# Will this change to a Trainium2 kernel pass its check?

The kernel runs 3 model parts in a row (t5enc, olmod, granited) on the 8 cores of one Trainium2 chip. It is written with Tile and Bass and kept as a source tree under src/, which a build step joins into one file. The check builds it, runs it in the instruction-level simulator with the race detector on, and compares the outputs with a reference. The source before the change passes.

## The change

~~~diff
--- a/src/common/handover.py
+++ b/src/common/handover.py
@@ -2,17 +2,24 @@
 from src.common.types import I32, OWN
 def columns_to_rows(exchange, rows, mine):
     exchange.gather(rows[:], mine[: rows.shape[0], :])
-def halves_to_columns(nc, out, banks, halves, n, ident):
-    flat, chunks, c = halves[:].rearrange("p r n -> p (r n)"), out.shape[1], 0
-    rows = 64 + n
-    both = ident[:rows, :].rearrange("p (a b) -> p a b", b=64)[:, :, :n]
-    for ps in banks:
-        m = ps.shape[1]
-        for i in range(m):
-            nc.tensor.matmul(ps[:, i], flat[:rows, c + i :: chunks], both, start=True, stop=True, skip_group_check=True)
-        nc.vector.tensor_copy(out[:64, c : c + m, :], ps[:, :, 0, :])
-        nc.scalar.copy(out[64:, c : c + m, :], ps[:, :, 1, :])
-        c += m
+def add_rows(nc, banks, rows, moves, start=False):
+    chunks = banks[0].shape[1]
+    for c in range(chunks):
+        for h, bank in enumerate(banks):
+            half = rows[:, 1024 * h + c : 1024 * (h + 1) : chunks]
+            kw = dict(start=start and c == 0, stop=False, skip_group_check=True)
+            nc.tensor.matmul(bank[64 * h : 64 * (h + 1), c, :], half, moves, **kw)
+def add_halves(nc, out, banks, halves, moves):
+    n, chunks = moves.shape[1], banks[0].shape[1]
+    for a in range(0, chunks, chunks // 2):
+        part = slice(a, a + chunks // 2)
+        for c in range(part.start, part.stop):
+            for h, bank in enumerate(banks):
+                rows = slice(64 * h, 64 * h + n)
+                kw = dict(start=False, stop=True, skip_group_check=True)
+                nc.tensor.matmul(bank[64 * h : 64 * (h + 1), c, :], halves[rows, c::chunks], moves[rows, :], **kw)
+        nc.vector.tensor_copy(out[:64, part, :], banks[0][:64, part, :])
+        nc.scalar.copy(out[64:, part, :], banks[1][64:, part, :])
 def own_of_halves(nc, out, halves, pid):
     flat, n = halves[:].rearrange("p r n -> p (r n)"), out.shape[0]
     nc.gpsimd.tensor_copy(out.bitcast(I32), flat[:n, bass.ds((pid % 4) * OWN, OWN)].bitcast(I32))
--- a/src/granited/config.py
+++ b/src/granited/config.py
@@ -7,7 +7,7 @@
 HID = 512
 KT_PITCH = 130
 EPS = 1e-5
-START, GATHERED = 4, 5
+START, GATHERED = 3, 5
 BATCHES = (2, 3, 3, 4, 1, 3, 2, 4, 1, 1, 0, 0)
 def input_shard_spec():
     columns, cache = (None, None, EVERY), (None, None, EVERY, None, None)
--- a/src/granited/residual.py
+++ b/src/granited/residual.py
@@ -1,14 +1,9 @@
 from src.common.exchange import halves
-from src.common.handover import halves_to_columns, own_of_halves
+from src.common.handover import own_of_halves
 from src.common.matmul import accumulate
 from src.common.transpose import columns, transposes
 from src.common.types import ALU, BF16, F32, OWN, P
-from src.granited.config import BATCH, KCH
-def transpose_input(k, halves):
-    xt = k.sb("xt_in", [P, KCH, BATCH], BF16)
-    banks = [k.ps("mm", [P // 2, KCH // 2, 2, BATCH], F32) for _ in range(2)]
-    halves_to_columns(k.nc, xt, banks, halves, BATCH, k.const["ident"])
-    return xt
+from src.granited.config import BATCH
 def own_slice(k, halves):
     own = k.sb("x_own", [64 + BATCH, OWN], BF16)
     own_of_halves(k.nc, own[:], halves, k.program.index())
--- a/src/granited/stages.py
+++ b/src/granited/stages.py
@@ -7,7 +7,7 @@
 from src.granited.mlp import down, gather_hidden, hidden
 from src.granited.norm import scaled_input
 from src.granited.oproj import gather_mix, project_out
-from src.granited.residual import add_and_gather, finish, own_slice, transpose_input, transpose_own
+from src.granited.residual import add_and_gather, finish, own_slice, transpose_own
 def prepare(k):
     build_constants(k)
     build_patterns(k)
@@ -15,6 +15,8 @@
     k.first_gain = gain_tile(k, "g_a", 0)
     k.own_half = k.sb("own_half", [64 + BATCH, BATCH], BF16)
     select_half(k.nc, k.own_half[:], k.const["ident"], k.program.index())
+def input_tile(k):
+    return k.sb("xt_in", [P, KCH, BATCH], BF16), k.mask
 def while_scattered(k):
     k.first_wkv = join_kv(k, k.w["wk", 0], k.w["wv", 0])
     key_blocks(k, k.w["kc", 0], ALL_BLOCKS[1::2], "first")
@@ -29,10 +31,8 @@
             k.landing[name, l] = k.sb(name, [P, *shape], BF16)
     k.landing["out", 0] = k.sb("out", [BATCH, D], BF16)
     k.exchange.open(list(k.landing.values()), sends=4 * LAYERS)
-def run(k, halves):
-    w = k.w
-    k.nc.scalar.preload_act_table(ACT.Sqrt)
-    xt, xr = transpose_input(k, halves), None
+def run(k, xt, halves):
+    w, xr = k.w, None
     own = own_slice(k, halves)
     for l in range(LAYERS):
         gain = gain_tile(k, "g_a", l) if l else k.first_gain
--- a/src/olmod/config.py
+++ b/src/olmod/config.py
@@ -20,7 +20,7 @@
 NR = NG // NT
 NEG = -(2.0**100)
 AHEAD = 2
-WARM_B, WARM_Z = 12, 4
+WARM_B = 4
 def input_shard_spec():
     cols, own, cache = (None, EVERY), (EVERY,), (None, EVERY, None, None)
     return {
--- a/src/olmod/mlp.py
+++ b/src/olmod/mlp.py
@@ -46,7 +46,7 @@
                 pipe.signal(copy(k.z_mine[:, at : at + 512], k.ps_z[n][q][64 * n : 64 * n + B, :]), "packed")
 def sum_partials(k):
     nc = k.nc
-    tiles, ps = column_halves(k)
+    tiles, ps = column_halves(k, "sum")
     with Pipeline(k, "sum_partials") as pipe:
         pipe.done("added", k.z_all, k.const["ident"])
         pipe.done("sum_packed", k.d_mine, k.gains, *k.junk, *tiles)
--- a/src/olmod/oproj.py
+++ b/src/olmod/oproj.py
@@ -28,13 +28,13 @@
     k.r_a = k.sb("r_a", [B, 1], F32)
     inverse_rms(k, k.r_a[:], ss[:])
     nc.vector.tensor_copy(k.a_all[:], values(k.b_all))
-    diag = k.sb("diag", [B, B], BF16)
-    nc.vector.tensor_scalar(diag[:], k.ident_f[:B, :B], k.r_a[:], None, ALU.mult)
+    k.diag = k.sb("diag", [B, B], BF16)
+    nc.vector.tensor_scalar(k.diag[:], k.ident_f[:B, :B], k.r_a[:], None, ALU.mult)
     k.x1t = k.sb("x1t", [P, DC, B], BF16)
     for half in range(2):
         part = range(DC // 2 * half, DC // 2 * (half + 1))
         for i, cols in enumerate(columns(rows, DC, part)):
-            accumulate(nc, k.ps_x1[half][:, i, :], [(cols, diag[:])], start=False, skip_group_check=True)
+            accumulate(nc, k.ps_x1[half][:, i, :], [(cols, k.diag[:])], start=False, skip_group_check=True)
         copier(nc, half)[1](k.x1t[:, part.start : part.stop, :], k.ps_x1[half][:])
 def first_residual_rows(k):
     k.nc.gpsimd.memset(k.x1n[32:64], 0.0)
--- a/src/olmod/output.py
+++ b/src/olmod/output.py
@@ -1,14 +1,24 @@
-from src.common.types import ALU, F32
-from src.olmod.config import B
+from src.common.handover import add_halves, add_rows
+from src.common.types import ALU, BF16, F32, P
+from src.olmod.config import B, DC, NL
 from src.olmod.rows import ROWS2, inverse_rms, sum_squares, values
-def second_residual(k):
-    nc = k.nc
-    parts = k.sb("ss_parts", [B, 2], F32)
-    for n in range(2):
-        sum_squares(k, parts[:, n : n + 1], k.d_all[64 * n : 64 * n + B])
-    for n in range(2):
-        nc.vector.tensor_tensor(k.ss_m[64 * n : 64 * n + B], parts[:, 0:1], parts[:, 1:2], ALU.add)
+def open_columns(k, n):
+    k.ps_x2 = [k.ps("x2", [P, DC, n], F32) for _ in range(2)]
+    add_rows(k.nc, k.ps_x2, k.x, k.const["ident"][:B, :n], start=True)
+    add_rows(k.nc, k.ps_x2, k.a_all[:].rearrange("b r n -> b (r n)"), k.diag[:, :n])
+def second_residual(k, xt, mask):
+    nc, n = k.nc, mask.shape[1]
+    parts = k.sb("ss_parts", [ROWS2, 1], F32)
+    sum_squares(k, parts[:], k.d_all)
+    halves = [parts[64 * h : 64 * h + B] for h in range(2)]
+    for h in range(2):
+        nc.vector.tensor_tensor(k.ss_m[64 * h : 64 * h + B], *halves, ALU.add)
     inverse_rms(k, k.ss_m[:], k.ss_m[:])
+    rows = k.sb("y_rows", [64 + n, 4, NL], BF16)
+    nc.vector.tensor_copy(rows[:], values(k.d_all)[: 64 + n])
+    moves = k.sb("y_moves", [64 + n, n], BF16)
+    nc.vector.tensor_scalar(moves[:], mask[: 64 + n], k.ss_m[: 64 + n], None, ALU.mult)
+    add_halves(nc, xt, k.ps_x2, rows[:].rearrange("p r n -> p (r n)"), moves)
     nc.vector.scalar_tensor_tensor(k.res[:ROWS2], values(k.d_all), k.ss_m[:], k.x1n[:ROWS2], ALU.mult, ALU.add)
 def store(k, queue):
     for n in range(2):
--- a/src/olmod/plan.py
+++ b/src/olmod/plan.py
@@ -20,11 +20,11 @@
     "down_f": place(B.at, PAGE, 2),
     "x1n": place(B.at + 2 * PAGE, PAGE),
     "res": place(B.at + 3 * PAGE, 2048),
+    "y_rows": place(B.at + 3 * PAGE + 2048, 2048),
     "sg": place(B.at + 4 * PAGE, PAGE),
     "xn": place(J.at, PAGE),
     "gains": place(S.end - 1024, 1024),
     "d_mine": place(E.at + 3072, 544),
-    "ss_all": place(E.at + 3072, 384),
     "e": place(N.at, 4352),
     "et": place(N.at + 4352, 3264),
     "x1t": place(N.at, 1536),
@@ -46,13 +46,15 @@
 PLACES |= pack(
     [(O.at, O.at + 3072), (S.at, S.end - 1024)],
     {
-        "xt": 1536, "sq": 384, "ss_mine": 384, "qkg": 768, "vn": 512, "ss_row": 32, "ss_junk": 384, "scales": 32, "mx": 32, "m": 32,
-        "nb": 32, "sums": 32, "den": 32, "diag_den": 384, "rden": 384, "mixt": 192, "ss_a": 32, "r_a": 32, "diag": 96,
+        "xt": 1536, "sq": 384, "ss_mine": 384, "ss_all": 384, "qkg": 768, "vn": 512, "ss_row": 32, "ss_junk": 384, "scales": 32, "mx": 32, "m": 32,
+        "nb": 32, "sums": 32, "den": 32, "diag_den": 384, "rden": 384, "mixt": 192, "ss_a": 32, "r_a": 32, "diag": 96, "y_moves": 64,
         "ss_parts": 32, "hid": (1024, 2),
     },
 )
 BANKS = {
     "tp": (7, 5, 6),
     "b": (0, 1, 2, 3, 4),
+    "sum": (2, 3),
+    "x2": (0, 1),
 }
 
--- a/src/olmod/rows.py
+++ b/src/olmod/rows.py
@@ -7,8 +7,8 @@
     return rows[:].bitcast(BF16)[:, :, :NL]
 def sum_squares(k, out, rows):
     k.nc.vector.tensor_reduce(out, rows[:, :, NL // 2 :], AX.XY, ALU.add)
-def column_halves(k):
-    tiles = [k.ps("b", [P, P], F32) for _ in range(2)]
+def column_halves(k, ring="b"):
+    tiles = [k.ps(ring, [P, P], F32) for _ in range(2)]
     return tiles, [t[64 * n : 64 * n + B, :] for n, t in enumerate(tiles)]
 def pack_half(k, n, ps, gains, mine):
     packed, cols = mine[:].bitcast(BF16), slice(P * (1 - n), P * (2 - n))
--- a/src/olmod/stages.py
+++ b/src/olmod/stages.py
@@ -4,11 +4,11 @@
 from src.olmod.attention import (
     denominators, keys_transpose, mix_to_rows, open_scores, scores, softmax, transpose_weights, weighted_values,
 )
-from src.olmod.config import AHEAD, B, DC, FH, HC, NG, NL, NR, NT, WARM_B, WARM_Z
+from src.olmod.config import AHEAD, B, DC, FH, HC, NG, NL, NR, NT, WARM_B
 from src.olmod.consts import build_gains, build_rotation
 from src.olmod.mlp import down, finish_down, gate_up, silu_product, sum_partials, transpose_hidden
 from src.olmod.oproj import first_residual, first_residual_rows, output_projection, residual_on_pe
-from src.olmod.output import second_residual
+from src.olmod.output import open_columns, second_residual
 from src.olmod.qkv import project_qk, project_v, rotate_qk, row_scales, transpose_x
 from src.olmod.rows import ROW, ROWS2
 def alloc_x(k):
@@ -65,12 +65,13 @@
 def feed_forward(k, idle):
     ex = k.exchange
     build_gains(k)
-    idle("small loads", "part 4", "part 5")
-    k.loads.take(2)
-    idle("first loads")
+    idle("small loads", "part 4", "first loads")
     output_projection(k)
     ex.gather_rows(k.b_all, k.b_mine, B)
     residual_on_pe(k)
+    idle("part 5")
+    k.loads.take(2)
+    idle("values")
     warm_pe(k, WARM_B, k.zeros, ring="tp")
     first_residual(k)
     idle("constants")
@@ -88,20 +89,21 @@
     down(k, range(3, FH))
     k.z_mine = k.sb("z_mine", [B, CORES * NL], BF16)
     finish_down(k)
-def finish(k, idle):
+def finish(k, idle, hand_over):
     ex, n = k.exchange, B // 2
     part = lambda peer, half: halves(k.z_mine, n)(half)[:, NL * peer : NL * (peer + 1)]
     ex.pairs(k.z_all, part, lambda rank, half: halves(k.z_all, n)(half)[:, rank, :], rows=n)
     first_residual_rows(k)
     ex.settle(k.ss_mine, k.a_mine, k.b_mine, k.z_mine)
+    xt, mask = hand_over()
+    open_columns(k, mask.shape[1])
     idle("settle", "first keys")
-    warm_pe(k, WARM_Z, k.zeros, ring="tp")
     k.d_mine = k.sb("d_mine", [B, ROW], F32)
     packed = sum_partials(k)
     place = lambda rank, half: halves(k.d_all, n, 64 * (rank // 4))(half)[:, rank % 4, :]
     ex.gather_pairs(k.d_all, halves(k.d_mine, n), place, rows=n)
     ex.close()
     idle("more keys")
-    second_residual(k)
-    return packed
+    second_residual(k, xt, mask)
+    return xt, packed
 
--- a/src/schedule.py
+++ b/src/schedule.py
@@ -1,6 +1,7 @@
 from src.common.consts import build_shared
 from src.common.handover import columns_to_rows
 from src.common.program import Layer, Program
+from src.common.types import ACT
 from src.granited import consts as granited_consts
 from src.granited import inputs as granited_inputs
 from src.granited import plan as granited_plan
@@ -37,9 +38,9 @@
     encoder_to_olmo(enc, olmo, part)
     olmod.attend(olmo, idle)
     olmod.feed_forward(olmo, idle)
-    olmo_to_granite(olmo, gran, idle)
+    xt = olmo_to_granite(olmo, gran, idle)
     gran.loads.beside = t5enc_output.store_outputs(enc, enc.nc.sync)
-    granited.run(gran, olmo.res)
+    granited.run(gran, xt, olmo.res)
     assert not late, list(late)
     for layer in (enc, olmo, gran):
         layer.loads.close()
@@ -47,6 +48,7 @@
     return {f"part {n}": part for n in range(TH, TT)} | {
         "small loads": lambda: granited_inputs.load_small(gran),
         "first loads": lambda: gran.loads.take(START),
+        "values": lambda: gran.loads.take(),
         "constants": lambda: granited.prepare(gran),
         "rotations": lambda: granited_consts.build_rotations(gran),
         "settle": lambda: t5enc_output.settle_outputs(enc),
@@ -83,8 +85,10 @@
         t5enc_output.send_output(enc, n)
     olmod.alloc_sends(olmo)
 def olmo_to_granite(olmo, gran, idle):
-    packed = olmod.finish(olmo, idle)
+    xt, packed = olmod.finish(olmo, idle, lambda: granited.input_tile(gran))
+    gran.nc.scalar.preload_act_table(ACT.Sqrt)
     gran.loads.take(GATHERED, behind=packed)
     granited.open_layers(gran)
     olmod_output.store(olmo, olmo.nc.sync)
+    return xt
 
--- a/src/t5enc/plan.py
+++ b/src/t5enc/plan.py
@@ -3,14 +3,12 @@
 from src.t5enc.config import FT, HALF, T, TT, ZW
 _QKV = C.at + 4096
 _MIX = F.at
-_HID1 = A.at + 20480
-assert _HID1 + 6144 * (FT - 1) == B.end
 assert J.end == K.at == _MIX + 54272
 PLACES = {
     "xraw": place(A.at, 24576),
-    "mixall": places(12288, A.at + 12288, A.at),
+    "mixall": place(A.at, 12288, 2),
     "xgT": place(B.at, 24576),
-    "wd": place(A.at, 20480),
+    "wd": place(B.at, 20480),
     "wk": place(_QKV, 8192),
     "wq": place(_QKV + 8192, 8192),
     "wv": place(_QKV + 16384, 8192),
@@ -30,7 +28,7 @@
     "warm": place(_MIX + 20480, 1024),
     "junk": place(_MIX + 23552, 1536),
     "junk2": place(_MIX + 35840, 1536),
-    "hidall": places(6144, *(F.at + 6144 * j for j in range(FT)), *(_HID1 + 6144 * j for j in range(FT - 1)), F.at + 6144 * FT),
+    "hidall": places(6144, *(F.at + 6144 * j for j in range(FT)), *(A.at + 6144 * j for j in range(FT - 1)), F.at + 6144 * FT),
     "Rh": place(H.at, 3072),
     "wg": place(K.at, 20480),
     "wu": place(K.at + 20480, 15360),
--- a/src/t5enc/stages.py
+++ b/src/t5enc/stages.py
@@ -101,8 +101,7 @@
 def feed_forward(k, landing, beside, first_rows):
     k.hidall = [[k.sb("hidall", [P, CORES, HALF], BF16, slot=FT * half + j) for j in range(FT)] for half in range(2)]
     k.x1all[1] = k.sb("x1all", [P, 2, CORES, HALF], BF16, slot=1)
-    tiles = [k.x1all[1], k.ssall[1], *k.hidall[0], *k.hidall[1], *landing]
-    k.exchange.open(tiles, sends=len(tiles) + 1)
+    k.exchange.open([*k.hidall[0], k.x1all[1], k.ssall[1]], sends=8)
     first, second = k.first_ffn
     ffn_matmuls(k, 0, 0, "g", first[0], (1,))
     ffn_matmuls(k, 0, 0, "u", first[1], (1,))
@@ -121,7 +120,8 @@
     k.loads.take(behind=k.last_mm)
     gate_up_whole(k, 0, 3)
     gate_up_whole(k, 0, 4)
-    beside()
+    k.exchange.close()
+    k.exchange.open([*k.hidall[1], *landing], sends=FT + len(landing), stream="hid")
     last = ffn_banks(k, 0)
     ffn_matmuls(k, 1, 0, "g", last[0])
     rstd_chain(k, 1)
@@ -132,4 +132,6 @@
         gate_up_whole(k, 1, j)
         if j == 2:
             first_rows()
+        if j == FT - 2:
+            beside()
 
~~~

## Review

The diff moves the load takes, the exchange opens and the idle hooks between stages, and src/schedule.py holds the hook table that it edits. This look asks which hook runs which load and in which order the three layers run them.

~~~text
$ cat -n src/schedule.py | sed -n '18,95p'
18	from src.t5enc import stages as t5enc
19	from src.t5enc.config import DOWN_PARTS, TH, TT
20	def run(tc, stack, ins, outs):
21	    program = Program(tc, stack)
22	    enc = Layer(program, "t5enc", t5enc_plan.PLACES, t5enc_plan.BANKS, ins, outs[0], lanes=10)
23	    olmo = Layer(program, "olmod", olmod_plan.PLACES, olmod_plan.BANKS, ins, outs[1])
24	    gran = Layer(program, "granited", granited_plan.PLACES, granited_plan.BANKS, ins, outs[2])
25	    enc.loads, olmo.loads, gran.loads = t5enc_inputs.load_list(enc), olmod_inputs.load_list(olmo), granited_inputs.load_list(gran)
26	    stack.enter_context(tc.manual_schedule())
27	    build_shared(program)
28	    t5enc.start(enc)
29	    t5enc.open_attention(enc)
30	    t5enc.attend(enc)
31	    part = encoder_parts(enc)
32	    first_loads = lambda: olmo.loads.until("k", behind=enc.last_mm)
33	    olmod.alloc_x(olmo)
34	    t5enc.feed_forward(enc, [olmo.xn, olmo.ss_all], first_loads, lambda: first_rows(enc, olmo, part))
35	    late = idle_work(enc, gran, part)
36	    idle = lambda *names: [late.pop(name)() for name in names]
37	    encoder_to_olmo(enc, olmo, part)
38	    olmod.attend(olmo, idle)
39	    olmod.feed_forward(olmo, idle)
40	    olmo_to_granite(olmo, gran, idle)
41	    gran.loads.beside = t5enc_output.store_outputs(enc, enc.nc.sync)
42	    granited.run(gran, olmo.res)
43	    assert not late, list(late)
44	    for layer in (enc, olmo, gran):
45	        layer.loads.close()
46	def idle_work(enc, gran, part):
47	    return {f"part {n}": part for n in range(TH, TT)} | {
48	        "small loads": lambda: granited_inputs.load_small(gran),
49	        "first loads": lambda: gran.loads.take(START),
50	        "constants": lambda: granited.prepare(gran),
51	        "rotations": lambda: granited_consts.build_rotations(gran),
52	        "settle": lambda: t5enc_output.settle_outputs(enc),
53	        "first keys": lambda: granited.while_scattered(gran),
54	        "more keys": lambda: granited.while_gathered(gran),
55	    }
56	def encoder_parts(enc):
57	    t5enc_output.alloc_outputs(enc)
58	    parts = iter(range(len(DOWN_PARTS)))
59	    def part(send=True):
60	        n = next(parts)
61	        t5enc_output.down_part(enc, n)
62	        if send:
63	            t5enc_output.send_output(enc, n)
64	        return enc.yown[n]
65	    return part
66	def first_rows(enc, olmo, part):
67	    columns_to_rows(enc.exchange, olmo.xn, part(send=False))
68	    olmod_inputs.load_rows(olmo)
69	    olmod_consts.build_constants(olmo)
70	    olmod_consts.build_attention_constants(olmo)
71	def encoder_to_olmo(enc, olmo, part):
72	    olmo.loads.until("v")
73	    for _ in range(1, TH):
74	        part(send=False)
75	    olmo.loads.take(AHEAD + 2)
76	    olmod_consts.build_late_constants(olmo)
77	    enc.nc.scalar.preload_act_table_set("natural_log_exp_and_others")
78	    olmod.project(olmo)
79	    enc.exchange.close()
80	    olmod.alloc_landing(olmo)
81	    t5enc_output.open_outputs(enc, olmo.landing)
82	    for n in range(TH):
83	        t5enc_output.send_output(enc, n)
84	    olmod.alloc_sends(olmo)
85	def olmo_to_granite(olmo, gran, idle):
86	    packed = olmod.finish(olmo, idle)
87	    gran.loads.take(GATHERED, behind=packed)
88	    granited.open_layers(gran)
89	    olmod_output.store(olmo, olmo.nc.sync)
~~~

The table shows the hooks are popped once each: first loads takes START entries and the diff adds values for one more. The diff also moves wd to B.at and hidall slots 5 to 8 to A.at in src/t5enc/plan.py; this look asks which encoder tiles share those bytes.

~~~text
$ cat -n src/t5enc/plan.py | sed -n '1,70p'
1	from src.common.arena import pack, place, places
2	from src.common.spans import A, B, C, D, E, F, G, H, I, J, K, M, N, O, Q, S
3	from src.t5enc.config import FT, HALF, T, TT, ZW
4	_QKV = C.at + 4096
5	_MIX = F.at
6	_HID1 = A.at + 20480
7	assert _HID1 + 6144 * (FT - 1) == B.end
8	assert J.end == K.at == _MIX + 54272
9	PLACES = {
10	    "xraw": place(A.at, 24576),
11	    "mixall": places(12288, A.at + 12288, A.at),
12	    "xgT": place(B.at, 24576),
13	    "wd": place(A.at, 20480),
14	    "wk": place(_QKV, 8192),
15	    "wq": place(_QKV + 8192, 8192),
16	    "wv": place(_QKV + 16384, 8192),
17	    "x1all": places(12288, M.at, C.at),
18	    "gs": place(_QKV + 8192, 4 * HALF, 2),
19	    "us": place(_QKV + 11264, 4 * HALF, 2),
20	    "ge": place(_QKV + 14336, 4 * HALF, 2),
21	    "hid": place(_QKV + 17408, 2 * HALF, 4),
22	    "yown": place(E.at, 512, 8),
23	    "kT": place(_MIX, 3072),
24	    "qT": place(_MIX + 3072, 3072),
25	    "v": place(_MIX + 6144, 3072),
26	    "Z": place(_MIX + 9216, 2 * ZW, 4),
27	    "SB": place(_MIX + 20480, 4 * T, 3),
28	    "P": place(_MIX + 29696, 2 * T, 4),
29	    "PT": place(_MIX + 35840, 4 * TT * HALF, 2),
30	    "warm": place(_MIX + 20480, 1024),
31	    "junk": place(_MIX + 23552, 1536),
32	    "junk2": place(_MIX + 35840, 1536),
33	    "hidall": places(6144, *(F.at + 6144 * j for j in range(FT)), *(_HID1 + 6144 * j for j in range(FT - 1)), F.at + 6144 * FT),
34	    "Rh": place(H.at, 3072),
35	    "wg": place(K.at, 20480),
36	    "wu": place(K.at + 20480, 15360),
37	    "wu_late": place(K.at + 35840, 5120),
38	    "wo": place(N.at, 8192),
39	}
40	PLACES |= pack(
41	    [(O.at, S.end)],
42	    {
43	        "xsl": 3072, "x1res": 3072, "mix": 3072, "x1g": 3072, "R": 3072, "sq": (768, 2), "flip": 256, "gT": 64, "gT2": 32,
44	        "gv": 256, "gv2": 512, "ss": 96, "ms": 32, "rstd": 32, "rstdh": 32, "hi": (32, 2), "lo": (32, 2), "mhalf": 32,
45	        "total": 32, "ssown": 1536, "ssall0": 1536, "nmax": (32, 4), "rsum": (32, 4), "probe": 32, "newton": (32, 3),
46	    },
47	)
48	assert PLACES["sq"].slots[-1] + 768 == Q.end and D.end == E.at and G.end == H.at
49	PLACES["ssall"] = places(1536, *PLACES.pop("ssall0").slots, *PLACES["R"].slots)
50	BANKS = {
51	    "warm": (2,),
52	    "gains": (3, 4),
53	    "R": (4, 5),
54	    "k": (0, 1, 2, 3),
55	    "xT": (4, 5, 6, 7),
56	    "acc": (7, 6),
57	    "S": (0, 2),
58	    "PT": (4, 5),
59	    "ss": (6, 4),
60	    "tot": (7,),
61	    "ffn": (0, 1, 2, 3),
62	    "down": (4, 5, 6, 5, 3, 2),
63	}
~~~

The listing is the source before the change, with hidall slots 5 to 8 from A.at + 20480 on and wd at A.at. The diff moves these slots to A.at, where mixall and xraw lie, and wd to B.at, where xgT lies. In src/granited/plan.py, which later tiles sit at A, B, C or F spans?

~~~text
$ grep -rnE '(place|places|pack)\(|^[A-Z, ]+ = |Span|\bload\(|\[\(?[A-Z]\.(at|end)' src/granited/plan.py
4:PLACES = {
5:    "kc": places(8192, D.at, I.at),
6:    "wq": places(8192, K.at + 16384, K.at),
7:    "wo": places(8192, K.at + 8192, B.at + 8192),
8:    "wk": place(G.at, 2048),
9:    "wv": place(G.at + 2048, 2048),
10:    "vc": place(G.at + 4096, 8192),
11:    "wkv": place(M.at + 8192, 4096),
12:    "gains": place(H.end - 192, 192),
13:    "gain_g_a": place(H.end - 1216, 1024),
14:    "own_half": place(H.end - 1280, 64),
15:    "angles_wide": place(H.end - 1792, 512),
16:    "angles": place(H.end - 1920, 128),
17:    "wgu": places(16384, L.at, F.at, A.at, A.at + 16384),
18:    "wd": places(8192, F.at + 16384, M.at, C.at, C.at + 8192),
21:PLACES |= pack([(N.at, O.end)], {"mg": (1024, 2), "xm": (1024, 2), "hg": (2048, 2), "xa": (1024, 2), "out": 4096})
22:PLACES |= pack(
29:PLACES |= pack(
38:BANKS = {
~~~

This look asks, for src/common/spans.py, which src/t5enc/plan.py imports on its line 2, where each span starts and how long it is.

~~~text
$ grep -rnE . src/common/spans.py
1:from dataclasses import dataclass
2:@dataclass(frozen=True)
3:class Span:
4:    at: int
5:    size: int
6:    @property
7:    def end(self):
8:        return self.at + self.size
9:    @property
10:    def whole(self):
11:        return self.at, self.end
12:_NEXT = [0]
13:def _span(size):
14:    at = _NEXT[0]
15:    _NEXT[0] += size
16:    return Span(at, size)
17:A = _span(24576)
18:B = _span(20480)
19:C = _span(16384)
20:D = _span(8192)
21:E = _span(4096)
22:F = _span(24576)
23:G = _span(12288)
24:H = _span(3072)
25:I = _span(8192)
26:J = _span(6144)
27:K = _span(24576)
28:L = _span(16384)
29:M = _span(12288)
30:N = _span(8192)
31:O = _span(6144)
32:Q = _span(10752)
33:S = _span(5984)
34:SHARED = _span(512)
35:SBUF_BYTES = 212832
36:assert _NEXT[0] == SBUF_BYTES, _NEXT
~~~

Granite vc sits at G.at+4096 for 8192 bytes and hidall slot 9 at F.at+30720 for 6144 bytes, so they share the last 6144 bytes of G; wk and wv sit over hidall slot 4. The fourth load matters. In which order does load_list issue them, in src/granited/inputs.py, which src/schedule.py line 25 calls?

~~~text
$ cat -n src/granited/inputs.py | sed -n '1,40p'
1	from src.common.stream import Load, LoadList, by_chunk, by_partition
2	from src.common.types import BF16, OWN, P
3	from src.granited.config import BATCHES, E, HID, KCH, LAYERS
4	def load_list(k):
5	    k.w, units = {}, []
6	    for l in range(LAYERS):
7	        names = [(_wq, l), (_wkv, l), (_vc, l)] if l else [(_kc, 0), (_wkv, 0), (_wq, 0), (_vc, 0)]
8	        gate_up = [(_wgu, l, half, which) for half in range(2) for which in range(2)]
9	        keys = [(_kc, l + 1)] if l + 1 < LAYERS else []
10	        names += [(_wo, l), *(keys + gate_up if l else gate_up + keys)]
11	        units += names + [(_wd, l, a) for a in range(2)]
12	    units = [(f"layer {args[0]}", lambda unit=unit, args=args: unit(k, *args)) for unit, *args in units]
13	    return LoadList(k.stream, k.name, units, batches=BATCHES)
14	def _tile(k, key, place, shape, slot=0):
15	    if key not in k.w:
16	        k.w[key] = k.sb(place, [P, *shape], BF16, slot=slot)
17	    return k.w[key]
18	def _rows(k, name, l):
19	    return by_partition(k.ins[name][l], KCH)
20	def _wq(k, l):
21	    return [Load(_tile(k, ("wq", l), "wq", [KCH, 256], l), _rows(k, "w_q", l))]
22	def _wkv(k, l):
23	    return [Load(_tile(k, (name, l), name, [KCH, E]), _rows(k, "w_" + name[1], l)) for name in ("wk", "wv")]
24	def _kc(k, l):
25	    return [Load(_tile(k, ("kc", l), "kc", [64 * E], l), k.ins["k_past"][l].rearrange("b o (q s) e -> (b o q) (s e)", q=4))]
26	def _vc(k, l):
27	    src = k.ins["v_past"][l].rearrange("(b1 b2) o (p c) e -> (b2 o p) b1 (c e)", b2=2, c=4)
28	    return [Load(_tile(k, ("vc", l), "vc", [16, 4 * E]), src)]
29	def _wo(k, l):
30	    return [Load(_tile(k, ("wo", l), "wo", [KCH, OWN], l), by_chunk(k.ins["w_o"][l]))]
31	def _wgu(k, l, half, which):
32	    t = _tile(k, ("wgu", l, half), "wgu", [2, KCH // 2, HID], 2 * (l % 2) + half)
33	    rows = slice(half * KCH // 2, (half + 1) * KCH // 2)
34	    return [Load(t, _rows(k, ("w_gate", "w_up")[which], l)[:, rows, :], part=t[:, which])]
35	def _wd(k, l, a):
36	    t = _tile(k, ("wd", l, a), "wd", [KCH, OWN], 2 * (l % 2) + a)
37	    return [Load(t, k.ins["w_down"][l].rearrange("(a p c) n -> a p c n", a=2, c=KCH)[a])]
38	def load_small(k):
39	    k.gains = k.sb("gains", [P, 2 * LAYERS, KCH], BF16)
40	    k.angles = k.sb("angles", [1, 2, 32], BF16)
~~~

The order is kc, wkv, wq, vc, so START 3 leaves vc, the fourth, for values; wk and wv lie on hidall slot 4 and vc on slots 4 and 9. From the part hooks of src/schedule.py lines 58-64: which hidall tiles, wd rows and PSUM bank does down_part read or fill for part 5?

~~~text
$ cat -n src/t5enc/output.py | sed -n '1,60p'
1	from src.common.matmul import accumulate
2	from src.common.pipeline import Pipeline
3	from src.common.types import BF16, CORES, F32, P
4	from src.t5enc.config import DC, DOWN_PARTS, FT, OUTPUT_PIECES, T, TH
5	def alloc_outputs(k):
6	    k.yall = k.nc.dram_tensor("t5enc_rows", [T, CORES - 1, DC], BF16)
7	    k.yown, k.down_done = [], []
8	def open_outputs(k, landing):
9	    k.exchange.open([k.yall, *landing], sends=2 + len(landing), stream="out")
10	    k.exchange.ready(landing)
11	def down_part(k, n):
12	    nc = k.nc
13	    tt, q0, q1 = DOWN_PARTS[n]
14	    half, i = divmod(tt, TH)
15	    wd = k.wd[:].rearrange("p i (q m) -> p i m q", m=2)
16	    acc = k.ps("down", [P, 2, q1 - q0], F32, slot=n)
17	    own = k.sb("yown", [P, 2 * (q1 - q0)], BF16, slot=n)
18	    with Pipeline(k, f"down_{n}") as pipe:
19	        pipe.done("summed", *k.hidall[half], k.wd, k.x1res, k.const["ident"])
20	        pipe.done("stored", acc, own)
21	        hidden = [
22	            (k.hidall[half][j][:, r, i * P : (i + 1) * P], wd[:, r * FT + j, :, q0:q1]) for j in range(FT) for r in range(CORES)
23	        ]
24	        accumulate(nc, acc[:], hidden, stop=False)
25	        for m in range(2):
26	            residual = (k.x1res[:, m, tt * P : (tt + 1) * P], k.const["ident"][:, q0:q1])
27	            last = accumulate(nc, acc[:, m, :], [residual], start=False, stop=m == 1)
28	        pipe.signal(last, "summed")
29	        pipe.wait(nc.vector, "summed")
30	        pipe.signal(nc.vector.tensor_copy(own[:].rearrange("t (q m) -> t m q", m=2), acc[:]), "stored")
31	    k.yown.append(own)
32	    k.down_done.append(pipe.section)
33	def send_output(k, n):
34	    tt, q0, q1 = DOWN_PARTS[n]
35	    rows, cols = slice(tt * P, (tt + 1) * P), slice(2 * q0, 2 * q1)
36	    k.exchange.to_rank0(lambda rank: k.yall[rows, rank - 1, cols], k.yown[n][:])
37	    k.nc.gpsimd.dma_start(out=k.out[rows, cols], in_=k.yown[n][:])
38	def settle_outputs(k):
39	    k.exchange.settle_rank0(k.yall[:])
40	def store_outputs(k, queue):
41	    flat = k.yall[:].rearrange("t r d -> t (r d)")
42	    def piece(rows):
43	        kw = dict(cond=k.at_rank0, bounds_check="skip_entire_dma")
44	        return lambda: queue.dma_start(out=k.out[rows, DC:], in_=flat[rows], **kw)
45	    n = T // OUTPUT_PIECES
46	    return [piece(slice(n * i, n * (i + 1))) for i in range(OUTPUT_PIECES)]
~~~

Part 5 takes slot 5 of ring down, which is bank 2, and reads wd, x1res and the hidall tiles of the half chosen by DOWN_PARTS. Which rings do olmod and granited allocate around it, which tiles may hold bank 2 or banks 0 and 1, and where do mask and memsets come from?

~~~text
$ grep -rnE '\.ps\("(b|tp|x2|sum|mm|s|kt|sc|att|[a-oq-z]+)", \[[^F]*F32|column_halves\(k|DOWN_PARTS =|\.mask\b|memset\(.*(d_all|ss_m|z_all|x1n|\[32|\[48|rows)|"(mm|tp|kt|k|kv|s)": \(|warm_pe\(k, W' src
src/olmod/stages.py:24:    k.nc.gpsimd.memset(k.d_all[:], 0.0)
src/olmod/stages.py:26:    k.nc.gpsimd.memset(k.ss_m[:], 1.0)
src/olmod/stages.py:74:    warm_pe(k, WARM_B, k.zeros, ring="tp")
src/olmod/stages.py:98:    warm_pe(k, WARM_Z, k.zeros, ring="tp")
src/olmod/mlp.py:10:        k.ps_gu = [k.ps("b", [P, HC], F32) for _ in range(2)]
src/olmod/mlp.py:28:        k.ps_z = [[k.ps("b", [P, 512], F32) for q in range(2)] for n in range(2)]
src/olmod/mlp.py:49:    tiles, ps = column_halves(k)
src/olmod/rows.py:10:def column_halves(k):
src/olmod/rows.py:11:    tiles = [k.ps("b", [P, P], F32) for _ in range(2)]
src/olmod/consts.py:13:    ps = k.ps("b", [B, 2, NL], F32)
src/olmod/consts.py:21:    ps = k.ps("b", [P, 6], F32)
src/olmod/plan.py:55:    "tp": (7, 5, 6),
src/olmod/attention.py:18:    k.ps_s = [k.ps("b", [P, 512 if i < 4 else P], F32) for i in range(5)]
src/olmod/attention.py:59:    ps = k.ps("b", [P, PAIRS], F32)
src/olmod/attention.py:65:        k.ps_mix = k.ps("b", [P, PAIRS], F32)
src/olmod/qkv.py:15:    k.ps_qk = k.ps("b", [P, 2 * HL, B], F32)
src/olmod/qkv.py:21:    ps_ss = k.ps("b", [1, 2, B], F32)
src/olmod/qkv.py:29:    ps = k.ps("b", [P, 2 * HL, B], F32)
src/olmod/qkv.py:41:    ps_v = k.ps("tp", [B, NL], F32)
src/olmod/qkv.py:50:    ps_t = k.ps("tp", [P, 2, B], F32)
src/olmod/oproj.py:14:    _, ps = column_halves(k)
src/olmod/oproj.py:19:    k.ps_x1 = [k.ps("b", [P, DC // 2, B], F32) for _ in range(2)]
src/olmod/oproj.py:40:    k.nc.gpsimd.memset(k.x1n[32:64], 0.0)
src/granited/norm.py:6:    g = k.ps("small", [P, BATCH], F32)
src/granited/norm.py:14:        v.scalar_tensor_tensor(out=full[:], in0=g[:], scalar=1.0 / D, in1=k.mask[:], op0=ALU.mult, op1=ALU.mult, accum_out=row[:])
src/granited/norm.py:17:        v.tensor_mul(full[:], g[:], k.mask[:])
src/granited/norm.py:23:    ms = k.ps("small", [P, parts[0].shape[1]], F32)
src/granited/mlp.py:7:    ps = k.ps("mm", [P, 2, P], F32)
src/granited/mlp.py:38:    ps = k.ps("mm", [P, 2, BATCH], F32)
src/granited/consts.py:6:    k.mask = k.sb("mask", [P, BATCH], BF16)
src/granited/consts.py:9:        nc.vector.tensor_copy(k.mask[rows, :], ident[rows, rows])
src/granited/consts.py:13:    nc.vector.tensor_copy(k.rep_m[:], k.mask[:].unsqueeze(1).to_broadcast([P, 4, BATCH]))
src/granited/consts.py:34:    turn = k.ps("small", [P, 2], F32)
src/granited/plan.py:39:    "s": (0,),
src/granited/plan.py:40:    "kt": (2, 3),
src/granited/plan.py:42:    "mm": (4, 5, 6),
src/granited/attention.py:9:    ps = k.ps("mm", [P, 3, BATCH], F32)
src/granited/attention.py:26:    rot = k.ps("mm", [P, GRP, BATCH], F32)
src/granited/attention.py:27:    rot_k = k.ps("small", [P, BATCH], F32)
src/granited/attention.py:35:    ps = k.ps("s", [P, 2, 512], F32)
(48 lines in all)
~~~

d_all and ss_m are memset in src/olmod/stages.py, mask is four copies of identity blocks, and granite ring kt is banks 2 and 3. The list was cut at 40 lines, and the printed ones show neither DOWN_PARTS nor the banks of ring small. The diff splits the encoder exchange and adds stream hid: what do open, close and the send counts wait for?

~~~text
$ cat -n src/common/exchange.py | sed -n '1,80p'
1	import concourse.bass as bass
2	from src.common.peers import FAR_ENGINES, peers_of, rank_of
3	from src.common.types import CORES, ENG, GROUPS
4	SLOTS = "R p f -> S p R f"
5	STACK = "R p f -> S (R p) f"
6	RING = 20
7	def halves(t, n, first=0):
8	    return lambda half: t[first + n * half : first + n * (half + 1)]
9	def _whole(tiles):
10	    return [t[:] for t in tiles]
11	class Exchange:
12	    def __init__(self, tc):
13	        self.tc = tc
14	        self.cc = self.guard = None
15	        self.sends = self.used = self.opened = 0
16	        self.parts = []
17	    def open(self, landing, sends, stream=None):
18	        assert self.cc is None
19	        sems = sends if self.opened else RING
20	        self.guard = self.tc.collective(replica_groups=GROUPS, shared_outs=_whole(landing), sems=sems, stream=stream)
21	        self.cc = self.guard.__enter__()
22	        self.sends, self.used, self.opened = sends, 0, self.opened + 1
23	    def ready(self, landing):
24	        self.cc.wait_entry_barrier(synchronizes=_whole(landing))
25	    def close(self):
26	        assert self.used == self.sends, (self.used, self.sends)
27	        self.guard.__exit__(None, None, None)
28	        self.cc = self.guard = None
29	    def _sem(self):
30	        self.used += 1
31	        return self.cc.sems[self.used - 1]
32	    def gather(self, every, mine, pattern=SLOTS):
33	        sem = self._sem()
34	        inc = self.cc.remote_dma_broadcast_einops(every, mine, remote_sem=sem, repeat=pattern)
35	        self.cc.wait_inc(sem, inc, acquire=[every])
36	    def _send(self, arm, sem, targets, rows, read=None):
37	        transfers = []
38	        for pa, engine, source, target in targets:
39	            to = bass.Dst(target, rid=pa.rid, pnc=pa.pnc, write_sem=sem.sem)
40	            form = bass.DmaForm("packet", rows=rows)
41	            transfers.append(bass.RemoteDMATransfer(dma_engine_mask=1 << engine, pieces=[([bass.Src(source)], [to])], forms=[form]))
42	        self.cc.remote_dma_fused(transfers, local_sem=read)
43	    def pairs(self, every, source, target, rows=32):
44	        sem = self._sem()
45	        for arm in self.tc.SwitchCoreId([ENG.Pool], n=128):
46	            mine = rank_of(arm)
47	            peers = enumerate(peers_of(arm))
48	            sends = [(pa, e, source(peer, h), target(mine, h)) for peer, (pa, engines) in peers for h, e in enumerate(engines)]
49	            self._send(arm, sem, sends, rows)
50	        self.cc.wait_inc(sem, 2 * CORES, acquire=[every[:]])
51	    def gather_pairs(self, every, source, target, rows=32):
52	        self.pairs(every, lambda peer, half: source(half), target, rows)
53	    def gather_rows(self, every, mine, n):
54	        half = n // 2
55	        self.gather_pairs(every, halves(mine, half), lambda rank, h: halves(every, half)(h)[:, rank, :], rows=half)
56	    def stack_row(self, every, mine):
57	        n = mine.shape[1] // 2
58	        part = lambda t, h: t[:, n * h : n * (h + 1)]
59	        self.gather_pairs(every, lambda h: part(mine, h), lambda rank, h: part(every[rank : rank + 1, :], h), rows=1)
60	    def to_rank0(self, target, mine):
61	        if not self.parts:
62	            self.far, self.read = self._sem(), self._sem()
63	        self.parts.append(mine)
64	        rows = mine.shape[0] // len(FAR_ENGINES)
65	        cuts = [(e, slice(rows * i, rows * (i + 1))) for i, e in enumerate(FAR_ENGINES)]
66	        for arm in self.tc.SwitchCoreId([ENG.Pool], n=128):
67	            rank = rank_of(arm)
68	            if rank:
69	                pa, _ = next(iter(peers_of(arm)))
70	                self._send(arm, self.far, [(pa, e, mine[cut, :], target(rank)[cut, :]) for e, cut in cuts], rows, self.read)
71	    def settle_rank0(self, every):
72	        n = len(self.parts) * len(FAR_ENGINES)
73	        for arm in self.tc.SwitchCoreId([ENG.Pool], n=128):
74	            if rank_of(arm):
75	                self.cc.wait_inc(self.read, n, acquire_for_writing=self.parts, block_collective=True)
76	            else:
77	                self.cc.wait_inc(self.far, n * (CORES - 1), acquire=[every])
78	    def settle(self, *sources):
79	        for t in sources:
80	            self.tc.nc.gpsimd.memset(t[0:1, 0:1], 0.0)
~~~

The code shows that close asserts used equals sends, that the first open takes 20 semaphores and later ones sends; entry-barrier rules lie in the library, still open. Part 5 now follows output_projection and xt_in is allocated earlier. Which olmod tiles sit in A, B, G or O, and which bytes and banks do xt_in and ring small take?

~~~text
$ grep -rnE '"[a-z0-9_]+": place\(|"xt_in"|"small": |^ +\[\([A-Z]\.|PAGE, |PAGE = ' src
src/olmod/plan.py:4:PAGE = 4096
src/olmod/plan.py:12:    "k": places(PAGE, *_KEYS),
src/olmod/plan.py:13:    "v": places(PAGE, *_VALUES),
src/olmod/plan.py:14:    "kt": place(F.at, PAGE, 6),
src/olmod/plan.py:15:    "wo": place(I.at, 8192),
src/olmod/plan.py:16:    "z_mine": place(I.at + PAGE, PAGE),
src/olmod/plan.py:19:    "down": place(A.at, 8192, 3),
src/olmod/plan.py:20:    "down_f": place(B.at, PAGE, 2),
src/olmod/plan.py:21:    "x1n": place(B.at + 2 * PAGE, PAGE),
src/olmod/plan.py:22:    "res": place(B.at + 3 * PAGE, 2048),
src/olmod/plan.py:23:    "sg": place(B.at + 4 * PAGE, PAGE),
src/olmod/plan.py:24:    "xn": place(J.at, PAGE),
src/olmod/plan.py:25:    "gains": place(S.end - 1024, 1024),
src/olmod/plan.py:26:    "d_mine": place(E.at + 3072, 544),
src/olmod/plan.py:27:    "ss_all": place(E.at + 3072, 384),
src/olmod/plan.py:28:    "e": place(N.at, 4352),
src/olmod/plan.py:29:    "et": place(N.at + 4352, 3264),
src/olmod/plan.py:30:    "x1t": place(N.at, 1536),
src/olmod/plan.py:31:    "mt_all": place(N.at + 1536, 1536),
src/olmod/plan.py:32:    "junk": place(N.at + 3072, 256, 2),
src/olmod/plan.py:33:    "hidt": place(N.at + 3584, 384, 2),
src/olmod/plan.py:39:    [(J.at + PAGE, J.end), Q.whole, H.whole],
src/olmod/plan.py:47:    [(O.at, O.at + 3072), (S.at, S.end - 1024)],
src/granited/plan.py:8:    "wk": place(G.at, 2048),
src/granited/plan.py:9:    "wv": place(G.at + 2048, 2048),
src/granited/plan.py:10:    "vc": place(G.at + 4096, 8192),
src/granited/plan.py:11:    "wkv": place(M.at + 8192, 4096),
src/granited/plan.py:12:    "gains": place(H.end - 192, 192),
src/granited/plan.py:13:    "gain_g_a": place(H.end - 1216, 1024),
src/granited/plan.py:14:    "own_half": place(H.end - 1280, 64),
src/granited/plan.py:15:    "angles_wide": place(H.end - 1792, 512),
src/granited/plan.py:16:    "angles": place(H.end - 1920, 128),
src/granited/plan.py:26:        "keep": 256, "swap": 256, "cos_sin": 32, "rot_full": 256, "rep_m": 256, "xt_in": 1024, "x_own": 512,
src/granited/plan.py:43:    "small": (7,),
src/granited/residual.py:8:    xt = k.sb("xt_in", [P, KCH, BATCH], BF16)
src/t5enc/plan.py:10:    "xraw": place(A.at, 24576),
src/t5enc/plan.py:13:    "wd": place(A.at, 20480),
src/t5enc/plan.py:14:    "wk": place(_QKV, 8192),
src/t5enc/plan.py:15:    "wq": place(_QKV + 8192, 8192),
src/t5enc/plan.py:16:    "wv": place(_QKV + 16384, 8192),
(54 lines in all)
~~~

Olmod down pages fill A.at for 24576 bytes, B holds down_f, x1n, res and sg, and small is bank 7. Keys and values spans were not shown. The search did not show the span that xt_in is packed into; it is now allocated before d_mine at E.at+3072. Which spans and banks do src/granited/plan.py lines 18-48 give?

~~~text
$ cat -n src/granited/plan.py | sed -n '1,48p'
1	from src.common.arena import pack, place, places
2	from src.common.spans import A, B, C, D, E, F, G, H, I, J, K, L, M, N, O, Q, S
3	from src.granited.config import BATCH, KT_PITCH
4	PLACES = {
5	    "kc": places(8192, D.at, I.at),
6	    "wq": places(8192, K.at + 16384, K.at),
7	    "wo": places(8192, K.at + 8192, B.at + 8192),
8	    "wk": place(G.at, 2048),
9	    "wv": place(G.at + 2048, 2048),
10	    "vc": place(G.at + 4096, 8192),
11	    "wkv": place(M.at + 8192, 4096),
12	    "gains": place(H.end - 192, 192),
13	    "gain_g_a": place(H.end - 1216, 1024),
14	    "own_half": place(H.end - 1280, 64),
15	    "angles_wide": place(H.end - 1792, 512),
16	    "angles": place(H.end - 1920, 128),
17	    "wgu": places(16384, L.at, F.at, A.at, A.at + 16384),
18	    "wd": places(8192, F.at + 16384, M.at, C.at, C.at + 8192),
19	}
20	assert A.end == B.at
21	PLACES |= pack([(N.at, O.end)], {"mg": (1024, 2), "xm": (1024, 2), "hg": (2048, 2), "xa": (1024, 2), "out": 4096})
22	PLACES |= pack(
23	    [Q.whole, (B.at + 16384, B.end)],
24	    {
25	        "kt": 2 * BATCH * KT_PITCH, "rot_q0": 256, "rot_q1": 256, "rot_k": 256, "mask": 64, "ones_d": 256, "eps": 32,
26	        "keep": 256, "swap": 256, "cos_sin": 32, "rot_full": 256, "rep_m": 256, "xt_in": 1024, "x_own": 512,
27	    },
28	)
29	PLACES |= pack(
30	    [J.whole, S.whole, E.whole, (H.at, H.end - 1280)],
31	    {
32	        "ptx": 4352, "gain_g_m": 1024, "xr": (256, 2), "qx": 2112, "xg": 1024, "qkv": 192, "vrep": 256, "p": 512, "vxp": 256,
33	        "mixn": 128, "hz": 512, "th": 512, "zu": 512, "hid": 256, "last": 128, "mix_send": (256, 2), "x_send": (128, 2),
34	        "h_send": (256, 2), "fin": 512, "diag": (128, 2), "dsum": (32, 2), "hi": (64, 2), "lo": (64, 2), "root": (128, 2),
35	        "rstd": (128, 2), "bias": (32, 2), "sums": (32, 2), "pn": (32, 2), "tot": (32, 2), "rinv": (32, 2), "pr": (32, 2), "hr": (32, 2),
36	    },
37	)
38	BANKS = {
39	    "s": (0,),
40	    "kt": (2, 3),
41	    "first": (5, 6),
42	    "mm": (4, 5, 6),
43	    "small": (7,),
44	}
~~~

The pack puts xt_in in Q.whole or the last 4096 bytes of B, where sg lies and the diff puts the encoder's wd, so not in E; rings kt, first, mm and small miss banks 0 and 1. From the split opens and split takes of the diff: which sends fall between the opens, and how do takes treat batches?

~~~text
$ grep -rnE 'k\.exchange\.(gather|stack|open|close|ready)|[bB]atch(es)?\b.*(=|:|\(|self)|def (take|until|pack)|rstd_chain\(k|gate_up_whole\(k|for start, end|k\.kt =|"sg"|FT = |DOWN_PARTS = ' src
src/olmod/stages.py:36:    k.exchange.stack_row(k.ss_all, k.ss_mine)
src/olmod/stages.py:64:    k.exchange.gather_rows(k.a_all, k.a_mine, B)
src/olmod/inputs.py:57:    k.sg = k.sb("sg", [B, 2, FL // 2], F32)
src/olmod/rows.py:13:def pack_half(k, n, ps, gains, mine):
src/olmod/plan.py:23:    "sg": place(B.at + 4 * PAGE, PAGE),
src/common/arena.py:16:def pack(spans, sizes):
src/common/arena.py:45:    def take(self, kind, name, slot, n):
src/common/stream.py:56:    def __init__(self, stream, layer, units, piece=None, batches=()):
src/common/stream.py:58:        self.batches, self.beside = iter(batches), []
src/common/stream.py:60:    def take(self, n=1, behind=None):
src/common/stream.py:69:    def until(self, name, behind=None):
src/common/stream.py:73:    def batch(self, behind):
src/granited/stages.py:31:    k.exchange.open(list(k.landing.values()), sends=4 * LAYERS)
src/granited/stages.py:53:        k.loads.batch(last)
src/granited/stages.py:59:        k.loads.batch(last)
src/granited/stages.py:66:    k.exchange.close()
src/granited/inputs.py:13:    return LoadList(k.stream, k.name, units, batches=BATCHES)
src/granited/mlp.py:33:    k.loads.batch(k.nc.tensor.transpose(ht[:], hid[:], k.const["ident"][:]))
src/granited/mlp.py:36:    k.exchange.gather_pairs(hg, halves(send, 64), lambda rank, half: halves(hg, 16, 32 * (rank % 4))(half)[:, rank // 4, :])
src/granited/consts.py:16:    k.kt = k.sb("kt", [P, BATCH, KT_PITCH], BF16)
src/granited/residual.py:30:    k.exchange.gather_pairs(dst, halves(send, 64), place)
src/granited/residual.py:44:    k.exchange.gather_pairs(every, halves(fin, 16), place, rows=16)
src/granited/oproj.py:11:    k.loads.batch(turned)
src/granited/oproj.py:12:    k.exchange.gather_pairs(mg, lambda half: send[:, half, :], lambda rank, half: halves(mg, 64)(half)[:, rank, :])
src/t5enc/stages.py:42:    k.exchange.open([*k.mixall, k.x1all[0], k.ssall[0]], sends=7)
src/t5enc/stages.py:99:    rstd_chain(k, 0)
src/t5enc/stages.py:100:    k.exchange.close()
src/t5enc/stages.py:105:    k.exchange.open(tiles, sends=len(tiles) + 1)
src/t5enc/stages.py:122:    gate_up_whole(k, 0, 3)
src/t5enc/stages.py:123:    gate_up_whole(k, 0, 4)
src/t5enc/stages.py:127:    rstd_chain(k, 1)
src/t5enc/stages.py:132:        gate_up_whole(k, 1, j)
src/t5enc/norm.py:57:    k.exchange.gather(flat(k.ssall[half]), flat(own), STACK)
src/t5enc/norm.py:58:def rstd_chain(k, half):
src/t5enc/config.py:10:FT = 5
src/t5enc/config.py:16:DOWN_PARTS = tuple((tt, 0, P) for tt in range(TT))
src/t5enc/output.py:9:    k.exchange.open([k.yall, *landing], sends=2 + len(landing), stream="out")
src/t5enc/output.py:10:    k.exchange.ready(landing)
src/t5enc/attention.py:73:    k.exchange.gather(k.mixall[half][:, pair, :, :], own)
src/t5enc/ffn.py:19:    k.exchange.gather(k.hidall[half][j][:], hid[:])
(42 lines in all)
~~~

BATCHES feeds loads.batch while take counts units, and 3 plus 1 plus 5 equals the former 4 plus 5. DOWN_PARTS gives one token tile per part, so parts 3 to 5 use half 1. From the new addition of parts[0:48] and parts[64:112] in the diff: which pages rule on start partitions of two inputs?

~~~text
$ grep -rnE '([sS]ame|[eE]qual|[dD]iffer|[mM]atch)[a-z]*.{0,40}partition|partition.{0,40}(same|equal|differ|match|must)|stream=|`stream`' docs
(library or docs, not printed)
~~~

The page 02-psum.md warns of a collision error when a TensorE write meets a ScalarE or VectorE read or write in one bank and quadrant at the same time. Still open: that overlap in add_halves, the bank of ps_x1, and the last read of xsl. Do these leave the kernel passing?

## Verdict

1. The change swaps encoder bytes (wd to B, late hidall to A), splits the exchange, delays part 5 and builds xt from an open PSUM sum.
2. Part 5 reads hidall half 1, wd and x1res (output.py 11-27; DOWN_PARTS gives tt = n). Slot 9 is F.at+30720 to F.at+36864, the end of G, inside vc. load_list puts vc fourth; START 3 stops after wq, and values runs after part 5. wk and wv, at G.at to G.at+4096, lie in slot 4, of half 0, whose part 0 runs in first_rows and whose other parts run in encoder_to_olmo.
3. Olmod down lies in A, over half 1; take(2) also follows part 5. take counts units: 3+1+5 equals 4+5.
4. Old and new wd plus hidall slots 5 to 8 cover the same A and B. Sends were 15 and are 8+7; the assert in close checks them. The sends between the opens were not all read.
5. x2 holds banks 0 and 1; sum and kt use 2 and 3, first 5 and 6, small 7. d_all and ss_m are memset; mask repeats identity blocks. xt_in lies in Q or the last page of B, apart from y_rows.
6. Open: ps_x1 in ring b against bank 2 of part 5, ss_all over xsl, pack's fit, mixed start partitions in the addition, and PE writing a bank that add_halves copies. The part 5 order weighs most and holds, so passing is likely.

Forecast: passes.

## The check

~~~text
tile_stack_t5enc_olmod_granited.py: 49 modules, 2347 lines
Relative error of output 0 in the simulator: 3.908e-03
Relative error of output 1 in the simulator: 6.238e-03
Relative error of output 2 in the simulator: 7.138e-03
1 passed
~~~

## What the pass rests on

The changed kernel passed with relative errors of at most 7.138e-03. The verdict gave most weight to taking vc after part 5, since vc covers hidall slot 9. What does src/common/arena.py do with a live tile when a new one is placed over its bytes?

~~~text
$ cat -n src/common/arena.py | sed -n '1,75p'
1	import math
2	from dataclasses import dataclass
3	import concourse.bass as bass
4	from src.common.spans import SHARED
5	from src.common.types import P, size_of
6	BANK_BYTES = 2048
7	BANKS = 8
8	@dataclass(frozen=True)
9	class Place:
10	    slots: tuple
11	    size: int
12	def place(at, size, slots=1):
13	    return Place(tuple(at + i * size for i in range(slots)), size)
14	def places(size, *at):
15	    return Place(at, size)
16	def pack(spans, sizes):
17	    spans, out = [list(s) for s in spans], {}
18	    for name, size in sizes.items():
19	        size, slots = size if isinstance(size, tuple) else (size, 1)
20	        size = -(-size // 32) * 32
21	        span = next((s for s in spans if s[1] - s[0] >= size * slots), None)
22	        assert span, f"no room for {name} ({size} x {slots}): {spans}"
23	        out[name] = place(span[0], size, slots)
24	        span[0] += size * slots
25	    return out
26	class Arena:
27	    def __init__(self, tc, stack):
28	        self.sbuf = stack.enter_context(tc.tile_pool(name="arena", bufs=1))
29	        self.psum = stack.enter_context(tc.tile_pool(name="banks", bufs=1, space=bass.MemoryType.PSUM))
30	        self.made = 0
31	    def _label(self, name):
32	        self.made += 1
33	        return f"{name}_{self.made}"
34	    def sbuf_tile(self, name, shape, dtype, at):
35	        label = self._label(name)
36	        return self.sbuf.tile(shape, dtype, name=label, tag=label, offset=at)
37	    def psum_tile(self, name, shape, dtype, bank):
38	        label = self._label(name)
39	        return self.psum.tile(shape, dtype, name=label, tag=label, offset=bank * BANK_BYTES)
40	class Plan:
41	    def __init__(self, prefix, places, banks):
42	        self.prefix, self.places, self.banks, self.turn = prefix, places, banks, {}
43	        for name, p in places.items():
44	            assert all(at % 32 == 0 and 0 <= at and at + p.size <= SHARED.at for at in p.slots), (prefix, name, p)
45	    def take(self, kind, name, slot, n):
46	        if slot is None:
47	            slot = self.turn[kind, name] = (self.turn.get((kind, name), -1) + 1) % n
48	        return slot % n
49	    def sb(self, arena, name, shape, dtype, slot=None, skip=0):
50	        where = self.places[name]
51	        size = math.prod(shape[1:]) * size_of(dtype)
52	        assert shape[0] <= P and skip + size <= where.size, f"{self.prefix}.{name}: {skip} + {size} bytes in {where}"
53	        at = where.slots[self.take("sb", name, slot, len(where.slots))] + skip
54	        return arena.sbuf_tile(f"{self.prefix}_{name}", shape, dtype, at)
55	    def ps(self, arena, name, shape, dtype, slot=None):
56	        ring = self.banks[name]
57	        size = math.prod(shape[1:]) * size_of(dtype)
58	        bank = ring[self.take("ps", name, slot, len(ring))]
59	        assert bank * BANK_BYTES + size <= BANKS * BANK_BYTES, f"{self.prefix}.{name}: bank {bank} + {size} bytes"
60	        return arena.psum_tile(f"{self.prefix}_ps_{name}", shape, dtype, bank)
~~~

The arena places tiles by fixed offset with its own tag and checks no live neighbour; pack asserts room for every name, and the changed kernel built, so the fit that was open is closed.

~~~text
$ grep -rnE 'offset=|overlap|manual_schedule|tile slot|release' docs/trainium-docs/programming-models/02-tile.md
(library or docs, not printed)
~~~

For tiles placed by hand with offset=, the Tile page has a first write wait for the last use of the tiles written there before. In a manual_schedule region without engines=, it has every engine follow the order of the source. So an early vc would likely wait. ps_x2 stays open across sum_partials: what writes and reads the sum banks in src/olmod/mlp.py, ahead of add_halves?

~~~text
$ cat -n src/olmod/mlp.py | sed -n '24,75p'
24	    step = [(k.hidt[half][:, f, :], k.wd[half][f][n][q]) for n in range(2)]
25	    return side_by_side(k.nc, accs, [step], start=half == f == 0, stop=half == 1 and f == FH - 1)
26	def down(k, blocks):
27	    if blocks[0] == 0:
28	        k.ps_z = [[k.ps("b", [P, 512], F32) for q in range(2)] for n in range(2)]
29	    for f in blocks:
30	        for q in range(2):
31	            down_block(k, 0, f, q)
32	def finish_down(k):
33	    with Pipeline(k, "finish_down") as pipe:
34	        pipe.done("summed", k.hidt[1], *k.wd_tiles[1])
35	        pipe.done("packed", k.z_mine, *k.ps_z[0], *k.ps_z[1])
36	        for f in range(FH):
37	            for q in range(2):
38	                last = down_block(k, 1, f, q)
39	                if f == FH - 1:
40	                    pipe.signal(last, "summed")
41	        for n in range(2):
42	            engine, copy = copier(k.nc, n)
43	            for q in range(2):
44	                pipe.wait(engine, "summed", q + 1)
45	                at = 1024 * n + 512 * q
46	                pipe.signal(copy(k.z_mine[:, at : at + 512], k.ps_z[n][q][64 * n : 64 * n + B, :]), "packed")
47	def sum_partials(k):
48	    nc = k.nc
49	    tiles, ps = column_halves(k, "sum")
50	    with Pipeline(k, "sum_partials") as pipe:
51	        pipe.done("added", k.z_all, k.const["ident"])
52	        pipe.done("sum_packed", k.d_mine, k.gains, *k.junk, *tiles)
53	        parts = [[(k.const["ident"][:B, :B], k.z_all[:, r, P * n : P * (n + 1)]) for n in range(2)] for r in range(CORES)]
54	        pipe.signal(side_by_side(nc, ps, parts), "added")
55	        pipe.wait(nc.scalar, "added")
56	        pipe.wait(nc.vector, "added")
57	        for n in range(2):
58	            if n:
59	                pipe.wait(nc.scalar, "scaled")
60	                pipe.wait(nc.vector, "squared")
61	            square, scale = pack_half(k, n, ps, k.gains[:, 1, :], k.d_mine)
62	            pipe.signal(square, "sum_packed" if n else "squared")
63	            pipe.signal(scale, "sum_packed" if n else "scaled")
64	    return pipe.section
~~~

sum_partials writes its two tiles with side_by_side and pack_half reads them into d_mine; d_all, gathered from d_mine, is what second_residual needs before add_halves ends the use of ps_x2. Does the kernel still build when sum takes banks 0 and 1, those of x2?

The change opens ps_x2 in banks 0 and 1 before sum_partials and closes it in add_halves after the gather of d_all. Ring sum is kept apart in banks 2 and 3. With sum in banks 0 and 1, the first write of its tiles must wait for the last use of ps_x2, which is the copies in add_halves. Those need d_all, which comes from d_mine, which pack_half fills from the sum tiles. That is a cycle through the tile slots, and the kernel should fail as a deadlock of Tile's scheduler at the build.

~~~diff
--- a/src/olmod/plan.py
+++ b/src/olmod/plan.py
@@ -54,7 +54,7 @@
 BANKS = {
     "tp": (7, 5, 6),
     "b": (0, 1, 2, 3, 4),
-    "sum": (2, 3),
+    "sum": (0, 1),
     "x2": (0, 1),
 }
 
~~~

Likely a deadlock at the build: Tile's scheduler should report that a sum tile (olmod_ps_sum) waits for its slot in bank 0 or 1, which ps_x2 (olmod_ps_x2) still holds; the 8 cores should not run.

~~~text
tile_stack_t5enc_olmod_granited.py: 49 modules, 2347 lines
E   concourse.bass_interp.DeadlockException: Deadlock detected!
E   Tile olmod_ps_sum_574_5170 (needed by I-9017, InstRemoteWaitInc from src/common/pipeline.py:10) is waiting for a slot of tag 'olmod_ps_sum_574' (without tag= or offset=, a tile's tag is its name) of pool 'banks' (bufs=1); live tiles on the bytes of that tag's free slots: olmod_ps_x2_567_4943.
E   If tiles on the same bytes must be live at the same time, give one of them other bytes, for example with offset= or a larger ring window.
Core 0 deadlocked waiting for tile slot olmod_ps_sum_574_5170 (space=PSUM, bytes=262144, tag=Some("olmod_ps_sum_574_banks_98")) in I-9017
(cores stuck: [0]; every core's waits and its program are in check.log)
1 failed
~~~

## Why

With the change, src/olmod/plan.py gives ring x2 banks 0 and 1 and ring sum banks 2 and 3. open_columns starts ps_x2 before sum_partials, and add_halves ends it after d_all is gathered from d_mine, which pack_half fills from the sum tiles. With sum moved to banks 0 and 1, Tile's scheduler deadlocked at the build: olmod_ps_sum waited for a slot whose bytes the live olmod_ps_x2 held. That run bears out the bank choice alone. The runs do not isolate the order of part 5 before the load of vc, whose bytes include those of hidall slot 9, nor the split encoder exchange.

In these runs the build held while the partial-sum tiles shared no bank with an open PSUM sum whose completion needed their result, and deadlocked when they did.

Read before the verdict: src/schedule.py:18-95, src/t5enc/plan.py:1-70, src/granited/inputs.py:1-40, src/t5enc/output.py:1-60, src/common/exchange.py:1-80, src/granited/plan.py:1-48.
